# Will this change to a Trainium2 kernel pass its check?

The kernel runs 3 model parts in a row (ditl, santa, persimmon) on the 8 cores of one Trainium2 chip. It is written with Tile and Bass and kept as a source tree under src/, which a build step joins into one file. The check builds it, runs it in the instruction-level simulator with the race detector on, and compares the outputs with a reference. The source before the change passes.

## The change

~~~diff
--- a/src/common/norm.py
+++ b/src/common/norm.py
@@ -1,7 +1,7 @@
 from src.common.types import ADD, BF16, MUL, POW, SUB
 def stats(nc, s, x, work, i):
     return s.dve.up(nc.vector.bn_stats(out=work[:, 6 * i : 6 * i + 6], in_=x))
-def normalise(nc, s, out, x, work, groups, eps, minus_half, rows=slice(0, 128), between=None):
+def normalise(nc, s, out, x, work, groups, eps, minus_half, rows=slice(0, 128)):
     w, at = work[rows], 6 * groups
     nc.vector.wait_ge(s.dve.sem, s.dve.n)
     n = s.dve.up(nc.vector.bn_aggr(out=w[:, at : at + 2], in_=w[:, :at]))
@@ -10,8 +10,6 @@
     nc.gpsimd.wait_ge(s.dve.sem, n)
     r = w[:, at + 3 : at + 4]
     n = s.pool.up(nc.gpsimd.tensor_tensor(out=r, in0=w[:, at + 2 : at + 3], in1=minus_half[rows], op=POW))
-    if between:
-        between()
     nc.vector.wait_ge(s.pool.sem, n)
     return [s.dve.up(nc.vector.tensor_scalar(out=out[:, i * 512 : (i + 1) * 512], in0=part, scalar1=w[:, at : at + 1], scalar2=r, op0=SUB, op1=MUL))
             for i, part in enumerate(x)]
--- a/src/ditl/attention.py
+++ b/src/ditl/attention.py
@@ -2,7 +2,7 @@
 from src.common.section import section
 from src.common.types import BF16, MUL
 from src.ditl import config as cfg
-from src.ditl import qkv
+from src.ditl import mod, qkv
 def unit(env, m, g, h):
     nc, c, index = env.nc, env.consts, 2 * g + h
     lo, free = 64 * h, 64 - 64 * h
@@ -50,7 +50,12 @@
 def run(env, m):
     c = env.consts
     with section(env, "a_attention") as s:
-        Pipeline(env, s, cfg.SCALE).run([unit(env, m, g, h) for g in range(2) for h in range(2)], lambda: qkv.last(env, m, s))
+        ps, late = env.arena.bank(7), []
+        early = {
+            (0, 2): lambda: late.append(mod.partial(env, m, s, 1, ps[:, 264:296], ps[:, 296:424])) or next(late[0]),
+            (0, 4): lambda: next(late[0], None),
+        }
+        Pipeline(env, s, cfg.SCALE).run([unit(env, m, g, h) for g in range(2) for h in range(2)], lambda: qkv.last(env, m, s), early)
         s.free(s.pe, m.q, m.k, m.v, m.pt, m.mw, m.mixq, c.ident, *env.arena.banks(*range(8)))
         s.free(s.dve, m.q, m.mw, m.rec, m.mixq, c.blocks, *env.arena.banks(*range(8)))
         s.free(s.act, m.pt, *env.arena.banks(*range(8)))
--- a/src/ditl/layer.py
+++ b/src/ditl/layer.py
@@ -19,7 +19,6 @@
     for name in ("b_mod", "b_up"):
         pack.load(nc.sync, name, env.ins["ditl_" + name])
     bias.load(nc.sync, m.brow, [env.ins[name][:] for name in ("ditl_b_o", "ditl_b_down")])
-    weights.mod(env, 1)
     return pack
 def attention_half(env):
     nc, tc = env.nc, env.tc
@@ -39,17 +38,17 @@
         qkv.fold(env, m, 1)
         pack.turn(nc, env.arena.bank(7), c.ident)
         pack.out(nc, m.bmod[:], "b_mod", "b_up")
-        mod.compute(env, m, 1, 0)
-        exchange.gather(cc, 3, m.z1[:], m.part1[:], "R i f -> S R (i f)")
-        warm.up(env, 5, 7, 1)
+        warm.up(env, 8, 7)
         qkv.first(env, m)
         consts.build_sums(env)
         qkv.second(env, m)
         env.stream.hold()
+        weights.mod(env, 1)
         weights.out(env)
         weights.up(env, range(0, 8))
         mod.load_gates(env, m)
         attention.run(env, m)
+        exchange.gather(cc, 3, m.z1[:], m.part1[:], "R i f -> S R (i f)")
         for g, mix in enumerate((m.mix0, m.mix1)):
             exchange.scatter(cc, 4, m.mixes[:, :, g, :], mix[:], "R p (S i) -> S p R i", wait=g == 1, acquire=m.mixes[:])
         mod.columns(env, m, 1)
--- a/src/ditl/ln.py
+++ b/src/ditl/ln.py
@@ -8,17 +8,17 @@
     with section(env, "a_ln1") as s:
         for i in range(2):
             norm.stats(nc, s, m.x[:, i * 512 : (i + 1) * 512], m.work, i)
-        part = mod.partial(env, m, s, 0)
-        ready = norm.normalise(nc, s, m.xn[:], norm.chunks(m.x), m.work, 2, cfg.EPS, c.minus_half, between=lambda: next(part))[-1]
-        next(part, None)
+        ready = norm.normalise(nc, s, m.xn[:], norm.chunks(m.x), m.work, 2, cfg.EPS, c.minus_half)[-1]
+        for _ in mod.partial(env, m, s, 0, a.bank(0), a.bank(1)[:, 0:128]):
+            pass
         one, two = norm.turn(nc, s, norm.places(env, 2, 8), [m.xn[:, k:1024:8] for k in range(8)], c.ident[:], [ready] * 2)
         for i, (eng, up, n, lo, hi, copy) in enumerate(((nc.vector, s.dve, one, 0, 5, nc.vector.tensor_copy), (nc.scalar, s.act, two, 5, 8, nc.scalar.copy))):
             eng.wait_ge(s.pe.sem, n)
             src = a.bank(2 + i).bitcast(BF16)[:, 0 : (hi - lo) * 128].rearrange("p (k g i) -> p g k i", k=hi - lo, g=2)
             up.up(copy(m.xt[:, :, lo:hi, :], src))
-        s.free(s.dve, m.x, m.xn, m.work, m.xt, c.minus_half, *a.banks(2))
+        s.free(s.dve, m.x, m.xn, m.work, m.xt, c.minus_half, *a.banks(0, 2))
         s.free(s.act, m.xt, *a.banks(2))
-        s.free(s.pe, c.ident, m.xn, *a.banks(2))
+        s.free(s.pe, c.ident, m.xn, *a.banks(0, 2))
         s.free(s.pool, m.work, c.minus_half)
 def second(env, m, s):
     nc, c = env.nc, env.consts
--- a/src/ditl/mod.py
+++ b/src/ditl/mod.py
@@ -16,23 +16,19 @@
     nc.vector.tensor_tensor(out=m.srow[:], in0=m.th[:], in1=m.cond[:], op=MUL)
     nc.tensor.matmul(ps, m.srow[:], c.ones[0:1, 0:1], start=True, stop=True)
     nc.vector.tensor_copy(m.sc[:], ps)
-def partial(env, m, s, part):
+def partial(env, m, s, part, ps, t):
     nc, c, n, w = env.nc, env.consts, TILES[part], env.stream.get(f"a_mod{part}")
-    ps, t, rows = env.arena.bank(0), env.arena.bank(1), (m.part0, m.part1)[part]
+    rows = (m.part0, m.part1)[part]
     for i in range(n):
         last = nc.tensor.matmul(ps[:, i : i + 1], w[:, i * 128 : (i + 1) * 128], m.sc[:], start=True, stop=True)
     nc.vector.wait_ge(s.pe.sem, s.pe.up(last))
     nc.tensor.wait_ge(s.dve.sem, s.dve.up(nc.vector.tensor_copy(m.own[:, 0:n], ps[:, 0:n])))
-    k = s.pe.up(nc.tensor.transpose(t[0:n, 0:128], m.own[:, 0:n], c.ident32[:]))
-    s.free(s.pe, w, m.sc, m.own, c.ident32, *env.arena.banks(0))
+    k = s.pe.up(nc.tensor.transpose(t[0:n], m.own[:, 0:n], c.ident32[:]))
+    s.free(s.pe, w, m.sc, m.own, c.ident32)
     yield
     nc.vector.wait_ge(s.pe.sem, k)
-    s.dve.up(nc.vector.tensor_copy(rows[:], t[0:n, 0:128]))
-    s.free(s.dve, m.own, rows, *env.arena.banks(0))
-def compute(env, m, part, which):
-    with section(env, f"a_mod{part}", which) as s:
-        for _ in partial(env, m, s, part):
-            pass
+    s.dve.up(nc.vector.tensor_copy(rows[:], t[0:n]))
+    s.free(s.dve, m.own, rows)
 def first_columns(env, m, s, ps):
     nc, c = env.nc, env.consts
     for h in range(2):
--- a/src/ditl/pipeline.py
+++ b/src/ditl/pipeline.py
@@ -38,7 +38,7 @@
             nc.vector.wait_ge(s.pe.sem, s.pe.up(last))
             unit.norm(s, self.out(k))
             self.late = (unit, self.out(k), s.dve.n) if unit.after else None
-    def run(self, units, early):
+    def run(self, units, early, steps):
         nc, s = self.nc, self.s
         for step in range(8):
             self.score(units, 0, step)
@@ -63,6 +63,8 @@
                 if before:
                     self.weigh(units, *before)
                 before = (k, j, self.freed[b])
+                if (k, j) in steps:
+                    steps[k, j]()
                 if j == 2 and self.late:
                     late, bank, count = self.late
                     late.after(s, bank, count)
~~~

## Review

Nothing has been printed yet besides the change. The change moves mod.partial for part 1 into the attention section and moves weights.mod(env, 1) later. Which files does src hold, and where do they lie?

~~~text
$ wc -l src/*
    1 src/NAME
  206 src/build.py
   28 src/common/arena.py
    6 src/common/bias.py
   15 src/common/columns.py
   57 src/common/consts.py
    9 src/common/env.py
   36 src/common/exchange.py
   18 src/common/groups.py
   28 src/common/norm.py
   26 src/common/section.py
   37 src/common/stream.py
   13 src/common/tokens.py
   14 src/common/types.py
   11 src/common/warm.py
    5 src/common/weights.py
   56 src/ditl/attention.py
    6 src/ditl/config.py
   41 src/ditl/ffn.py
   79 src/ditl/layer.py
   35 src/ditl/ln.py
   68 src/ditl/mod.py
   36 src/ditl/out.py
   72 src/ditl/pipeline.py
   47 src/ditl/plan.py
   93 src/ditl/qkv.py
   17 src/ditl/weights.py
   24 src/main.py
    5 src/persimmon/config.py
   22 src/persimmon/keys.py
   46 src/persimmon/layer.py
   22 src/persimmon/ln.py
   15 src/persimmon/out.py
   40 src/persimmon/plan.py
   25 src/persimmon/prepare.py
   23 src/persimmon/proj.py
   50 src/persimmon/rotate.py
   24 src/persimmon/scores.py
   25 src/persimmon/softmax.py
   51 src/persimmon/values.py
   13 src/persimmon/weights.py
   68 src/santa/attention.py
    5 src/santa/config.py
   63 src/santa/ffn.py
   39 src/santa/fold.py
  132 src/santa/layer.py
   37 src/santa/ln.py
   44 src/santa/out.py
   45 src/santa/plan.py
   54 src/santa/qkv.py
   14 src/santa/weights.py
   10 src/schedule.py
 1956 total
~~~

The listing shows the source files, among them src/ditl/layer.py with 79 lines. How does src/ditl/layer.py order the loads, the mod computation and the attention section before the change?

~~~text
$ cat -n src/ditl/layer.py | sed -n '1,79p'
1	from src.common import bias, columns, consts, exchange, tokens, warm
2	from src.common.types import ACT, ALL
3	from src.ditl import attention, ffn, ln, mod, out, plan, qkv, weights
4	from src.santa import weights as santa_weights
5	def start(env):
6	    nc, m = env.nc, env.ditl
7	    nc.scalar.preload_act_table(ACT.Tanh)
8	    runs = tokens.own_rows(env.ins["ditl_x"], env.pid)
9	    for i, eng in ((2, nc.scalar), (0, nc.sync), (1, nc.scalar), (3, nc.sync)):
10	        p, n, rows = runs[i]
11	        eng.dma_start(out=m.x[p : p + n, :], in_=rows)
12	        if i == 2:
13	            mod.load(env, m)
14	    weights.mod(env, 0)
15	    weights.qkv(env)
16	    mod.load_first(env, m)
17	    qkv.load(env, m)
18	    pack = columns.Pack(m.rows)
19	    for name in ("b_mod", "b_up"):
20	        pack.load(nc.sync, name, env.ins["ditl_" + name])
21	    bias.load(nc.sync, m.brow, [env.ins[name][:] for name in ("ditl_b_o", "ditl_b_down")])
22	    weights.mod(env, 1)
23	    return pack
24	def attention_half(env):
25	    nc, tc = env.nc, env.tc
26	    m = env.ditl = env.arena.table("a", plan.TABLE)
27	    nc.vector.memset(m.v[:], 1.0)
28	    landing = [m.z0[:], m.z1[:], m.xs0[:], m.xs1[:], m.mixes[:]]
29	    with tc.collective(replica_groups=ALL, shared_outs=landing, sems=5) as cc:
30	        pack = start(env)
31	        c = consts.build(env)
32	        mod.silu(env, m)
33	        ln.first(env, m)
34	        exchange.gather(cc, 0, m.z0[:], m.part0[:], "R i f -> S R (i f)")
35	        for g, xs in enumerate((m.xs0, m.xs1)):
36	            exchange.gather(cc, 1 + g, xs[:], m.xt[:, g], "R p k i -> S p R k i")
37	        consts.build_rest(env)
38	        qkv.prepare(env, m)
39	        qkv.fold(env, m, 1)
40	        pack.turn(nc, env.arena.bank(7), c.ident)
41	        pack.out(nc, m.bmod[:], "b_mod", "b_up")
42	        mod.compute(env, m, 1, 0)
43	        exchange.gather(cc, 3, m.z1[:], m.part1[:], "R i f -> S R (i f)")
44	        warm.up(env, 5, 7, 1)
45	        qkv.first(env, m)
46	        consts.build_sums(env)
47	        qkv.second(env, m)
48	        env.stream.hold()
49	        weights.out(env)
50	        weights.up(env, range(0, 8))
51	        mod.load_gates(env, m)
52	        attention.run(env, m)
53	        for g, mix in enumerate((m.mix0, m.mix1)):
54	            exchange.scatter(cc, 4, m.mixes[:, :, g, :], mix[:], "R p (S i) -> S p R i", wait=g == 1, acquire=m.mixes[:])
55	        mod.columns(env, m, 1)
56	        mod.gate(env, m, 0, 0)
57	        warm.up(env, 8, 7)
58	def feed_forward_half(env, load_next):
59	    m = env.ditl
60	    out.run(env, m)
61	    mod.gate(env, m, 1, 0)
62	    warm.up(env, 5, 7)
63	    out.norm_second(env, m)
64	    env.stream.hold()
65	    santa_weights.projections(env)
66	    weights.down(env, range(0, 2))
67	    load_next(env)
68	    ffn.up(env, m)
69	    weights.down(env, range(2, 8))
70	    ffn.down(env, m)
71	def finish(env, cc, slot):
72	    m = env.ditl
73	    exchange.to_core_0(env, cc, slot, [env.y0_all[r] for r in range(8)], m.y[:], env.y0_all[:, :, :])
74	def store(env, parts):
75	    if not parts:
76	        return
77	    with exchange.on_core_0(env):
78	        for p, n, rows in (tokens.all_rows(env.outs[0])[i] for i in parts):
79	            env.nc.sync.dma_start(out=rows.rearrange("i r f -> r i f"), in_=env.y0_all[:, p : p + n, :])
~~~

The listing shows src/ditl/pipeline.py with 72 lines, which the change gives a steps argument. In which order do its stages issue, and which PSUM banks and waits does each use?

~~~text
$ cat -n src/ditl/pipeline.py | sed -n '1,72p'
1	from src.common.types import ACT, AX, BF16, MAX
2	TURNED = slice(448, 512)
3	class Unit:
4	    def __init__(self, scores, maxima, turn, shift, keys, weigh, norm, after=None):
5	        self.scores, self.maxima, self.turn, self.shift = scores, maxima, turn, shift
6	        self.keys, self.weigh, self.norm, self.after = keys, weigh, norm, after
7	class Pipeline:
8	    def __init__(self, env, s, scale):
9	        self.env, self.nc, self.s, self.scale = env, env.nc, s, scale
10	        self.read, self.freed = [0, 0], [0, 0]
11	        self.tiles = self.copied = 0
12	        self.late = None
13	    def out(self, k):
14	        return self.env.arena.bank(6 + k % 2)
15	    def score(self, units, k, step):
16	        if k >= len(units):
17	            return
18	        nc, s, unit, i = self.nc, self.s, units[k], step // 2
19	        pair = self.env.arena.bank(2 * (i % 2), 2)
20	        if step % 2 == 0:
21	            nc.tensor.wait_ge(s.dve.sem, self.read[i % 2])
22	        last = unit.scores[i](pair, step % 2)
23	        if step % 2:
24	            nc.vector.wait_ge(s.pe.sem, s.pe.up(last))
25	            src, dst = unit.maxima[i](pair)
26	            self.read[i % 2] = self.maxed = s.dve.up(nc.vector.tensor_reduce(out=dst, in_=src, axis=AX, op=MAX, negate=True))
27	    def turn(self, unit, k):
28	        nc, s, t = self.nc, self.s, self.out(k)[:, TURNED].bitcast(BF16)
29	        nc.tensor.wait_ge(s.dve.sem, self.maxed)
30	        nc.tensor.wait_ge(s.act.sem, self.copied)
31	        nc.vector.wait_ge(s.pe.sem, s.pe.up(unit.turn(t)))
32	        self.ready = s.dve.up(unit.shift(t))
33	    def weigh(self, units, k, j, n):
34	        nc, s, unit = self.nc, self.s, units[k]
35	        nc.tensor.wait_ge(s.act.sem, n)
36	        last = unit.weigh(j, self.out(k))
37	        if j == 7:
38	            nc.vector.wait_ge(s.pe.sem, s.pe.up(last))
39	            unit.norm(s, self.out(k))
40	            self.late = (unit, self.out(k), s.dve.n) if unit.after else None
41	    def run(self, units, early):
42	        nc, s = self.nc, self.s
43	        for step in range(8):
44	            self.score(units, 0, step)
45	            if step == 3:
46	                early()
47	        self.turn(units[0], 0)
48	        for step in range(2):
49	            self.score(units, 1, step)
50	        before = None
51	        for k, unit in enumerate(units):
52	            nc.tensor.wait_ge(s.dve.sem, self.ready)
53	            for j in range(8):
54	                b = self.tiles % 2
55	                self.tiles += 1
56	                nc.tensor.wait_ge(s.act.sem, self.freed[b])
57	                last, src, dst = unit.keys[j](self.env.arena.bank(4 + b))
58	                nc.scalar.wait_ge(s.pe.sem, s.pe.up(last))
59	                self.freed[b] = s.act.up(nc.scalar.activation(dst, src, ACT.Exp, scale=self.scale))
60	                if j == 7 and k + 1 < len(units):
61	                    self.turn(units[k + 1], k + 1)
62	                self.score(units, k + 1 + (j > 5), (j + 2) % 8)
63	                if before:
64	                    self.weigh(units, *before)
65	                before = (k, j, self.freed[b])
66	                if j == 2 and self.late:
67	                    late, bank, count = self.late
68	                    late.after(s, bank, count)
69	                    self.late, self.copied = None, s.act.n
70	        self.weigh(units, *before)
71	        late, bank, count = self.late
72	        late.after(s, bank, count)
~~~

The listing shows src/ditl/attention.py with 56 lines, where the change adds the early steps on bank 7. Which columns of which banks do its own matmuls, transposes and copies use?

~~~text
$ cat -n src/ditl/attention.py | sed -n '1,56p'
1	from src.ditl.pipeline import Pipeline, Unit
2	from src.common.section import section
3	from src.common.types import BF16, MUL
4	from src.ditl import config as cfg
5	from src.ditl import qkv
6	def unit(env, m, g, h):
7	    nc, c, index = env.nc, env.consts, 2 * g + h
8	    lo, free = 64 * h, 64 - 64 * h
9	    queries = m.q[:, h, g].rearrange("p r i -> p (r i)")
10	    keys = m.k[:, h].rearrange("p g r i -> p (g r i)")
11	    def score(i):
12	        def f(pair, b):
13	            q = queries[:, i * 128 : (i + 1) * 128]
14	            return nc.tensor.matmul(pair[:, b, :], q, keys[:, b * 512 : (b + 1) * 512], start=True, stop=True)
15	        return f
16	    def maxima(i):
17	        return lambda pair: (pair.rearrange("p b f -> p (b f)"), m.mw[:, index, free + i : free + i + 1])
18	    def key(j):
19	        def f(bank):
20	            last = nc.tensor.matmul(bank, keys[:, j * 128 : (j + 1) * 128], queries, start=True, stop=True)
21	            return last, bank, m.pt[:, index % 2, j, :]
22	        return f
23	    def turn(t):
24	        return nc.tensor.transpose(t, m.mw[:, index, :], c.ident[:])
25	    def shift(t):
26	        out = queries[free : free + 64].rearrange("p (b f) -> p b f", b=4)
27	        src = t[free : free + 64].unsqueeze(1).broadcast_to([64, 4, 128])
28	        return nc.vector.tensor_tensor(out=out, in0=src, in1=c.blocks[free : free + 64], op=MUL)
29	    def weigh(j, bank):
30	        for i in range(4):
31	            last = nc.tensor.matmul(bank[:, 65 * i : 65 * i + 65], m.pt[:, index % 2, j, i * 128 : (i + 1) * 128], m.v[:, j, h, :],
32	                                    start=j == 0 and i == 0, stop=j == 7, skip_group_check=True)
33	        return last
34	    def norm(s, bank):
35	        out = bank[:, 0:260].rearrange("p (t f) -> p t f", t=4)
36	        rec = m.rec[:, index, :]
37	        n = s.dve.up(nc.vector.reciprocal(rec, out[:, :, 64]))
38	        nc.vector.wait_ge(s.dve.sem, n)
39	        s.dve.up(nc.vector.tensor_tensor(out=m.mixq[:, 4 * g : 4 * g + 4, lo : lo + 64], in0=out[:, :, 0:64],
40	                                         in1=rec.unsqueeze(2).broadcast_to([128, 4, 64]), op=MUL))
41	    def after(s, bank, n):
42	        t, mix = bank.bitcast(BF16)[:, 0:512], (m.mix0, m.mix1)[g]
43	        nc.tensor.wait_ge(s.dve.sem, n)
44	        for i in range(4):
45	            last = nc.tensor.transpose(t[:, i * 128 : (i + 1) * 128], m.mixq[:, 4 * g + i, :], c.ident[:])
46	        nc.scalar.wait_ge(s.pe.sem, s.pe.up(last))
47	        s.act.up(nc.scalar.copy(mix[:], t))
48	        s.free(s.act, mix)
49	    return Unit([score(i) for i in range(4)], [maxima(i) for i in range(4)], turn, shift, [key(j) for j in range(8)], weigh, norm, after if h else None)
50	def run(env, m):
51	    c = env.consts
52	    with section(env, "a_attention") as s:
53	        Pipeline(env, s, cfg.SCALE).run([unit(env, m, g, h) for g in range(2) for h in range(2)], lambda: qkv.last(env, m, s))
54	        s.free(s.pe, m.q, m.k, m.v, m.pt, m.mw, m.mixq, c.ident, *env.arena.banks(*range(8)))
55	        s.free(s.dve, m.q, m.mw, m.rec, m.mixq, c.blocks, *env.arena.banks(*range(8)))
56	        s.free(s.act, m.pt, *env.arena.banks(*range(8)))
~~~

Before the change mod.partial and ln.first both free banks that the arena's banks call returns; the change frees banks(0, 2) in ln.first and no banks in mod.partial. What does src/common/arena.py return for banks and bank, and how does it place tiles?

~~~text
$ cat -n src/common/arena.py | sed -n '1,28p'
1	from src.common.types import F32, KB, P
2	SLAB = 207 * KB
3	BANK = 512
4	class Arena:
5	    def __init__(self, nc, stack):
6	        self.nc = nc
7	        self.base = -(-nc.sbuf_base // 32) * 32
8	        self.slab = stack.enter_context(nc.sbuf_tensor("slab", [P, SLAB // 4], F32))
9	        assert nc.sbuf_base == self.base + SLAB
10	        pairs = [nc.alloc_psum_tensor(f"pair{i}", [P, 2, BANK], F32) for i in range(2)]
11	        self.psum = [pairs[0], pairs[0], pairs[1], pairs[1], *(nc.alloc_psum_tensor(f"bank{i}", [P, 1, BANK], F32) for i in range(4, 8))]
12	    def place(self, name, shape, dtype, at):
13	        size = 4 if dtype == F32 else 2
14	        for d in shape[1:]:
15	            size *= d
16	        assert at % 32 == 0 and at + size <= SLAB, (name, at, size)
17	        return self.nc.alloc_sbuf_tensor_at(name, list(shape), dtype, offset=self.base + at)
18	    def table(self, layer, rows):
19	        out = Table()
20	        for name, (shape, dtype, at) in rows.items():
21	            setattr(out, name, self.place(f"{layer}_{name}", shape, dtype, at))
22	        return out
23	    def bank(self, i, n=1):
24	        return self.psum[i][:, :, :] if n == 2 else self.psum[i][:, i % 2 if i < 4 else 0, :]
25	    def banks(self, *which):
26	        return list({id(self.psum[i]): self.psum[i] for i in which}.values())
27	class Table:
28	    pass
~~~

The change loads a_mod1 after env.stream.hold() in attention_half rather than before. How does src/common/stream.py place a loaded weight, and what does hold do?

~~~text
$ cat -n src/common/stream.py | sed -n '1,37p'
1	from src.common.types import BF16, KB
2	SLOT = 8 * KB
3	SLOTS = 12
4	RING = 104 * KB
5	CACHE = 80 * KB
6	class Stream:
7	    def __init__(self, env):
8	        self.env, self.loads = env, {}
9	        self.sems = [env.tc.alloc_semaphore(f"slot{i}") for i in range(SLOTS + 3)]
10	        self.gate, self.held, self.opened, self.passed = env.tc.alloc_semaphore("gate"), 0, 0, 0
11	        self.paused = env.tc.alloc_semaphore("paused")
12	    def hold(self):
13	        self.held += 1
14	    def pause(self):
15	        self.held += 1
16	        self.passed = self.held
17	        with self.env.tc.tile_critical(name="pause", done={(self.paused, 1): []}):
18	            self.env.nc.sync.wait_ge(self.gate, self.held)
19	            self.env.nc.sync.nop().then_inc(self.paused, 1)
20	    def go(self, engine):
21	        self.opened += 1
22	        engine.nop().then_inc(self.gate, 1)
23	    def load(self, name, shape, srcs, slot):
24	        at = RING + slot * SLOT if slot < SLOTS else CACHE + (slot - SLOTS) * SLOT
25	        t = self.env.arena.place(f"w_{name}", shape, BF16, at)
26	        parts, done, sem = srcs(t), {}, self.sems[slot]
27	        with self.env.tc.tile_critical(name=f"load_{name}", done=done):
28	            if self.passed < self.held:
29	                self.passed = self.held
30	                self.env.nc.sync.wait_ge(self.gate, self.held)
31	            for view, src in parts:
32	                self.env.nc.sync.dma_start(out=view, in_=src).then_inc(sem, 16)
33	            done[(sem, 16 * len(parts))] = [t[:]]
34	        self.loads[name] = t
35	        return t
36	    def get(self, name):
37	        return self.loads[name]
~~~

attention.run passes qkv.last as the callback that runs at step 3 and the section qkv.second precedes it. Which banks, engines and streamed weights does src/ditl/qkv.py use?

~~~text
$ cat -n src/ditl/qkv.py | sed -n '1,80p'
1	from src.common.section import section
2	from src.common.types import ACT, ADD, MUL
3	from src.ditl import mod
4	Q, K, V = range(3)
5	def load(env, m):
6	    for i, n in enumerate("qkv"):
7	        env.nc.sync.dma_start(out=m.b3[:, i, :], in_=env.ins[f"ditl_b_{n}"][:].unsqueeze(0))
8	def prepare(env, m):
9	    nc = env.nc
10	    for h, lo in ((0, 64), (1, 0)):
11	        nc.vector.memset(m.q[lo : lo + 64, h], 0.0)
12	        nc.vector.memset(m.k[lo : lo + 64, h], 1.0)
13	    nc.vector.memset(m.mw[:], 0.0)
14	def fold(env, m, which):
15	    nc, a, c, w = env.nc, env.arena, env.consts, env.stream.get("a_qkv")
16	    with section(env, "a_fold", which) as s:
17	        ps = a.bank(6)
18	        mod.first_columns(env, m, s, ps)
19	        ready = s.dve.n
20	        nc.scalar.wait_ge(s.dve.sem, ready)
21	        for k in range(8):
22	            scale = m.cols[:, k : k + 1]
23	            if k < 5:
24	                nc.vector.wait_ge(s.dve.sem, ready)
25	                s.dve.up(nc.vector.tensor_scalar(out=m.wf[:, :, k, :], in0=w[:, :, k, :], scalar1=scale, scalar2=None, op0=MUL))
26	            else:
27	                s.act.up(nc.scalar.activation(m.wf[:, :, k, :], w[:, :, k, :], ACT.Copy, scale=scale))
28	        nc.tensor.wait_ge(s.dve.sem, ready)
29	        for i in (Q, K):
30	            col = ps[:, 16 + i : 17 + i]
31	            for k in range(8):
32	                nc.tensor.matmul(col, w[:, i, k, :], m.sh[:, k : k + 1], start=k == 0, stop=False)
33	            nc.tensor.matmul(col, m.b3[0:1, i, :], c.ones[0:1, 0:1], start=False, stop=True)
34	        row = ps[0:1, 128:256]
35	        for k in range(8):
36	            nc.tensor.matmul(row, m.sh[:, k : k + 1], w[:, V, k, :], start=k == 0, stop=False)
37	        nc.vector.wait_ge(s.pe.sem, s.pe.up(nc.tensor.matmul(row, c.ones[0:1, 0:1], m.b3[0:1, V, :], start=False, stop=True)))
38	        s.dve.up(nc.vector.tensor_copy(m.qkb[:], ps[:, 16:18]))
39	        s.dve.up(nc.vector.tensor_copy(m.vrow[:], row))
40	        s.free(s.pe, w, m.z0, m.sh, m.b3, c.ones, *a.banks(6))
41	        s.free(s.dve, w, m.sh, m.cols, m.bm1, m.wf, m.qkb, m.vrow, *a.banks(6))
42	        s.free(s.act, w, m.cols, m.wf)
43	class Half:
44	    def __init__(self, env, m, s, g):
45	        self.env, self.m, self.s, self.g, self.nc, self.xs = env, m, s, g, env.nc, (m.xs0, m.xs1)[g]
46	    def turned(self, i, b, engines, go=False):
47	        nc, m, s, ps = self.nc, self.m, self.s, self.env.arena.bank(b)
48	        for k in range(8):
49	            last = nc.tensor.matmul(ps, m.wf[:, i, k, :], self.xs[:, :, k, :], start=k == 0, stop=k == 7)
50	            if go and k == 0:
51	                self.env.stream.go(nc.tensor)
52	        n = s.pe.up(last)
53	        for h, eng in enumerate(engines):
54	            rows = slice(64 * h, 64 * h + 64)
55	            out, src, bias = (m.q, m.k)[i][rows, h, self.g].rearrange("p r i -> p (r i)"), ps[rows], m.qkb[rows, i : i + 1]
56	            eng.wait_ge(s.pe.sem, n)
57	            if eng is nc.vector:
58	                s.dve.up(nc.vector.tensor_scalar_add(out, src, bias))
59	            else:
60	                s.act.up(nc.scalar.activation(out, src, ACT.Identity, bias=bias))
61	    def values(self, b):
62	        nc, m, s, c, ps = self.nc, self.m, self.s, self.env.consts, self.env.arena.bank(b)
63	        nc.tensor.matmul(ps.rearrange("p (j f) -> p j f", j=4), c.ones[0:1, :], m.vrow[:].unsqueeze(1).broadcast_to([1, 4, 128]), start=True, stop=False, skip_group_check=True)
64	        for j in range(4):
65	            for k in range(8):
66	                for r in range(2):
67	                    last = nc.tensor.matmul(ps[64 * r : 64 * r + 64, 128 * j : 128 * j + 128], self.xs[:, 2 * j + r, k, :], m.wf[:, V, k, :], start=False, stop=k == 7, skip_group_check=True)
68	        nc.scalar.wait_ge(s.pe.sem, s.pe.up(last))
69	        s.act.up(nc.scalar.copy(m.v[:, 4 * self.g : 4 * self.g + 4, :, 0:64], ps.rearrange("p (j h f) -> p j h f", j=4, h=2)))
70	def free(env, m, s, xs, banks, *turned):
71	    s.free(s.pe, m.wf, xs, m.vrow, env.consts.ones, *env.arena.banks(*banks))
72	    s.free(s.dve, m.qkb, *turned, *env.arena.banks(*banks))
73	    s.free(s.act, m.qkb, m.v, *turned, *env.arena.banks(*banks))
74	def first(env, m):
75	    nc = env.nc
76	    with section(env, "a_qkv0", 0) as s:
77	        half = Half(env, m, s, 0)
78	        half.turned(K, 0, (nc.vector, nc.scalar))
79	        half.turned(Q, 1, (nc.vector, nc.scalar))
80	        half.values(4)
~~~

Stream.load places a weight with a slot below 12 at RING plus slot times 8 KB. Which calls in src/ditl/weights.py share slot 1?

~~~text
$ cat -n src/ditl/weights.py | sed -n '1,17p'
1	from src.common.weights import tiled
2	def mod(env, part):
3	    cols = (slice(0, 2048), slice(2048, 6144))[part]
4	    env.stream.load(f"a_mod{part}", [128, cols.stop - cols.start], lambda t: [(t[:], env.ins["ditl_w_mod"][:, cols])], slot=part)
5	def rows(env, name, slots, js=None):
6	    for j in js if js is not None else range(len(slots)):
7	        env.stream.load(f"a_{name}{j}", [128, 4, 1024], lambda t, j=j: [(t[:], tiled(env.ins[f"ditl_w_{name}"], 4 * j, 4))], slot=slots[j])
8	def qkv(env):
9	    env.stream.load("a_qkv", [128, 3, 8, 128], lambda t: [(t[:, i], env.ins[f"ditl_w_{n}"].rearrange("(p k) c -> p k c", k=8)) for i, n in enumerate("qkv")], slot=2)
10	def out(env):
11	    rows(env, "o", (8, 9))
12	def up(env, js):
13	    for j in js:
14	        part = (512 * j, 512 * j + 512)
15	        env.stream.load(f"a_up{j}", [128, 8, 512], lambda t, part=part: [(t[:], tiled(env.ins["ditl_w_up"], 0, 8, part))], slot=(10, 11, 0, 1, 2, 3, 4, 5)[j])
16	def down(env, js):
17	    rows(env, "down", (6, 7, 10, 11, 0, 1, 2, 3), js)
~~~

Slot 1 holds a_mod1, 4096 BF16 columns, and a_up3, as line 15 gives it slot 1; in traced order a_up3 loads before attention reads a_mod1. The listing shows src/main.py and src/schedule.py. Does src/main.py set scheduling options or traced order that could move the load of a_up3 behind the attention section?

~~~text
$ cat -n src/main.py | sed -n '1,24p'
1	from contextlib import ExitStack
2	from concourse import mybir
3	from src.common.arena import Arena
4	from src.common.env import Env
5	from src.common.stream import Stream
6	from src import schedule
7	EIGHT = ("core_a", "core_b", "hbm")
8	def input_shard_spec():
9	    return {
10	        "ditl_w_mod": (EIGHT, None), "ditl_cond": (None, EIGHT),
11	        **{f"ditl_w_{n}": (None, EIGHT) for n in "qkv"}, **{f"ditl_b_{n}": (EIGHT,) for n in "qkv"},
12	        "santa_w_q": (None, EIGHT), "santa_b_q": (EIGHT,),
13	        "santa_w_up": (None, EIGHT), "santa_b_up": (EIGHT,), "santa_w_down": (EIGHT, None),
14	        **{f"persimmon_w_{n}": (None, EIGHT) for n in "qkvo"}, **{f"persimmon_b_{n}": (EIGHT,) for n in "qkvo"},
15	        "persimmon_k_past": (None, EIGHT, None, None), "persimmon_v_past": (None, EIGHT, None, None),
16	    }
17	def tile_stack_ditl_santa_persimmon_kernel(tc, ins, outs):
18	    nc, engines = tc.nc, mybir.EngineType
19	    with ExitStack() as stack:
20	        env = Env(tc, ins, outs, Arena(nc, stack))
21	        stack.enter_context(tc.manual_schedule(engines={engines.PE, engines.DVE, engines.Pool, engines.SP}))
22	        env.pid = nc.partition_id([engines.SP, engines.Activation])
23	        env.stream = Stream(env)
24	        schedule.run(env)
~~~

The lines of src/ditl/qkv.py ended at 80 and showed stream.go inside Half.turned. Which of second and last passes go, and which banks do they use beside bank 7?

~~~text
$ cat -n src/ditl/qkv.py | sed -n '74,93p'
74	def first(env, m):
75	    nc = env.nc
76	    with section(env, "a_qkv0", 0) as s:
77	        half = Half(env, m, s, 0)
78	        half.turned(K, 0, (nc.vector, nc.scalar))
79	        half.turned(Q, 1, (nc.vector, nc.scalar))
80	        half.values(4)
81	        free(env, m, s, m.xs0, (0, 4), m.q, m.k)
82	def second(env, m):
83	    nc = env.nc
84	    with section(env, "a_qkv1", 1) as s:
85	        half = Half(env, m, s, 1)
86	        half.turned(K, 5, (nc.vector, nc.scalar), go=True)
87	        half.values(6)
88	        free(env, m, s, m.xs1, (5, 6), m.k)
89	def last(env, m, s):
90	    half = Half(env, m, s, 1)
91	    half.turned(Q, 7, (env.nc.scalar, env.nc.scalar))
92	    s.free(s.pe, m.wf, m.xs1)
93	    s.free(s.act, m.qkb)
~~~

src/main.py line 21 enters tc.manual_schedule with the engines PE, DVE, Pool and SP. How do the docs pages describe raw tensors from alloc_sbuf_tensor_at or sbuf_tensor under Tile, whose later write overlaps a tensor that is read afterwards in traced order?

~~~text
$ grep -rnE 'sbuf_tensor|raw tensor|last use|same bytes|Deadlock detected' docs/trainium-docs/programming-models
(library or docs, not printed)
~~~

The grep pointed to docs/trainium-docs/programming-models/02-tile.md line 154: tensors that alloc_sbuf_tensor_at puts on shared bytes under different names count as aliases, and outside a critical section's body and at its edges Tile orders their uses as if they were overlapping uses of a single tensor. What do lines 146 to 172 add on which order, traced or lifetime, applies?

~~~text
$ cat -n docs/trainium-docs/programming-models/02-tile.md | sed -n '146,172p'
(library or docs, not printed)
~~~

Slot 1 is decided: a_mod1 takes 4096 BF16 columns, 8 KB, at 104 KB + 8 KB = 112 KB, and a_up3 takes 8 x 512 BF16, 8 KB, at the same address. What does the check report on the changed kernel?

## Verdict

1. The change loads a_mod1 after stream.hold() and reads it inside a_attention, at pipeline step (0, 2); step (0, 4) copies the transposed result to part1.
2. Slot 1: weights.py line 4 places a_mod1 there; line 15 gives a_up3 slot 1 as well. Stream.load (stream.py lines 24-25) puts both at 112 KB, each 8 KB.
3. Before, mod.compute (layer.py line 42) read a_mod1 ahead of weights.up (line 50). Now weights.up(range(0, 8)) is traced between the load of a_mod1 and attention.run (line 52).
4. Tensors that alloc_sbuf_tensor_at puts on shared bytes under different names count as aliases, and outside a critical section's body and at its edges Tile orders their uses as if they were overlapping uses of a single tensor (02-tile.md line 154). main.py line 21 names SP for manual_schedule, and weights.up is traced after weights.mod. The load of a_up3 thus follows that of a_mod1, and the attention section follows a_up3. The partial matmuls meet a_up3's bytes under the name a_mod1: likely a bad read, otherwise wrong values.
5. Bank 7: columns 264:296 and 296:424 lie apart from 0:260 (attention.py line 35) and 448:512 (pipeline.py line 2). qkv.last also uses bank 7 through its Q pass (qkv.py line 91); its ACT reads against the new matmuls were not worked through, open.
6. Deadlock: go stands in qkv.second (line 86), ahead of attention, so the gate opens; no cycle was found.
7. Open: the later part1 gather and the longer warm-up, weighed as minor.

Forecast: bad read.

## The check

~~~text
tile_stack_ditl_santa_persimmon.py: 50 modules, 1801 lines
E   concourse.bass_interp.WorkerFailure: Worker process crashed during simulation: 1 (exit code 1), 2 (exit code 1), 3 (exit code 1), 4 (exit code 1), 5 (exit code 1), 6 (exit code 1), 7 (exit code 1), 8 (exit code 1)
E   Worker 1 raised RuntimeError: Attempt to read data for sbuf tensor timed_kernel/w_a_mod1_556 (id: 68) accessed memory that's potentially conflicting with
E     - timed_kernel/w_a_up3_587 (debug: Some(OpDebugInfo(OpDebugInfoData { op_name: None, tensorizer_id: None, filename: Some("tile_stack_ditl_santa_persimmon.py"), lineno: Some(35), bass_funcname: Some("common_arena__Arena.place"), kernel_name: Some("test_tile_stack_ditl_santa_persimmon:timed_kernel"), 
E    [len(self.mem_ids) = 195]
E   caused by RuntimeError: in instruction I-688: OpDebugInfo(OpDebugInfoData { op_name: None, tensorizer_id: None, filename: Some("tile_stack_ditl_santa_persimmon.py"), lineno: Some(371), bass_funcname: Some("ditl_mod__partial"), kernel_name: Some("test_tile_stack_ditl_santa_persimmon:timed_kernel"), 
E   (The other workers' errors are in this exception's `raised`, and on stderr.)
1 failed
~~~

## Finding the cause

The output answers that the report names a_mod1 read where w_a_up3 wrote last. Slot 1 serves mod1 and up3; src/ditl/weights.py gives slots 6 and 7 to down alone, which layer.py traces after attention.run. Which lines of src place other tiles by arena.place, arena.table or slot?

~~~text
$ grep -rnE '\.place\(|\.table\(|slot=|slots|RING|CACHE|KB' src
src/ditl/layer.py:25:    m = env.ditl = env.arena.table("a", plan.TABLE)
src/ditl/plan.py:1:from src.common.types import BF16, F32, KB
src/ditl/plan.py:2:A = 4 * KB
src/ditl/plan.py:5:    "x1": ([128, 1024], F32, A + 2 * KB),
src/ditl/plan.py:6:    "xn": ([128, 1024], BF16, A + 6 * KB),
src/ditl/plan.py:7:    "work": ([128, 64], F32, A + 8 * KB),
src/ditl/plan.py:8:    "own": ([128, 32], F32, A + 8 * KB + 256),
src/ditl/plan.py:9:    "cond": ([1, 128], BF16, A + 40 * KB),
src/ditl/plan.py:10:    "th": ([1, 128], F32, A + 41 * KB),
src/ditl/plan.py:11:    "srow": ([1, 128], BF16, A + 42 * KB),
src/ditl/plan.py:12:    "sc": ([128, 1], BF16, A + 8 * KB + 448),
src/ditl/plan.py:13:    "cols": ([128, 48], F32, A + 8 * KB + 480),
src/ditl/plan.py:14:    "bmod": ([128, 80], F32, A + 8 * KB + 672),
src/ditl/plan.py:15:    "rows": ([80, 128], BF16, A + 9 * KB + 32),
src/ditl/plan.py:16:    "part0": ([16, 128], BF16, A + 9 * KB + 288),
src/ditl/plan.py:17:    "part1": ([32, 128], BF16, A + 9 * KB + 544),
src/ditl/plan.py:18:    "y": ([128, 1024], BF16, A + 10 * KB),
src/ditl/plan.py:19:    "pt": ([128, 2, 8, 512], BF16, A + 12 * KB),
src/ditl/plan.py:20:    "xs0": ([128, 8, 8, 64], BF16, A + 12 * KB),
src/ditl/plan.py:21:    "xs1": ([128, 8, 8, 64], BF16, A + 20 * KB),
src/ditl/plan.py:22:    "hid": ([128, 32, 128], BF16, A + 28 * KB),
src/ditl/plan.py:23:    "wf": ([128, 3, 8, 128], BF16, A + 28 * KB),
src/ditl/plan.py:24:    "xt": ([128, 2, 8, 64], BF16, A + 34 * KB),
src/ditl/plan.py:25:    "sh": ([128, 8], BF16, A + 36 * KB),
src/ditl/plan.py:26:    "bm1": ([128, 2, 8], BF16, A + 36 * KB + 32),
src/ditl/plan.py:27:    "qkb": ([128, 2], F32, A + 36 * KB + 64),
src/ditl/plan.py:28:    "b3": ([1, 3, 128], BF16, A + 36 * KB + 128),
src/ditl/plan.py:29:    "vrow": ([1, 128], BF16, A + 36 * KB + 896),
src/ditl/plan.py:30:    "brow": ([128, 1024], BF16, A + 76 * KB),
src/ditl/plan.py:31:    "q": ([128, 2, 2, 8, 64], BF16, A + 44 * KB),
src/ditl/plan.py:32:    "k": ([128, 2, 2, 8, 64], BF16, A + 48 * KB),
src/ditl/plan.py:33:    "v": ([128, 8, 2, 65], BF16, A + 52 * KB),
src/ditl/plan.py:34:    "mw": ([128, 4, 128], BF16, A + 54 * KB + 256),
src/ditl/plan.py:35:    "mixq": ([128, 8, 128], BF16, A + 55 * KB + 256),
src/ditl/plan.py:36:    "rec": ([128, 4, 4], F32, A + 57 * KB + 256),
src/ditl/plan.py:37:    "mix0": ([128, 512], BF16, A + 58 * KB),
src/ditl/plan.py:38:    "mix1": ([128, 512], BF16, A + 59 * KB),
src/ditl/plan.py:39:    "mixes": ([128, 8, 2, 64], BF16, A + 60 * KB),
src/ditl/plan.py:40:    "h2": ([128, 8, 128], BF16, A + 62 * KB),
src/ditl/plan.py:41:    "gate0": ([128, 1024], F32, A + 68 * KB),
(138 lines in all)
~~~

A change of slot is one cure, so tiles placed by offset near 152 KB matter. At which offsets do the santa and persimmon plans and the constants lie?

~~~text
$ grep -rnE KB src/common/consts.py
(nothing)
~~~

A cure may instead move loads behind attention.run, so the order on SP counts. What does the changed src/ditl/layer.py hold in attention_half and feed_forward_half now?

~~~text
$ cat -n src/ditl/layer.py | sed -n '30,70p'
30	        c = consts.build(env)
31	        mod.silu(env, m)
32	        ln.first(env, m)
33	        exchange.gather(cc, 0, m.z0[:], m.part0[:], "R i f -> S R (i f)")
34	        for g, xs in enumerate((m.xs0, m.xs1)):
35	            exchange.gather(cc, 1 + g, xs[:], m.xt[:, g], "R p k i -> S p R k i")
36	        consts.build_rest(env)
37	        qkv.prepare(env, m)
38	        qkv.fold(env, m, 1)
39	        pack.turn(nc, env.arena.bank(7), c.ident)
40	        pack.out(nc, m.bmod[:], "b_mod", "b_up")
41	        warm.up(env, 8, 7)
42	        qkv.first(env, m)
43	        consts.build_sums(env)
44	        qkv.second(env, m)
45	        env.stream.hold()
46	        weights.mod(env, 1)
47	        weights.out(env)
48	        weights.up(env, range(0, 8))
49	        mod.load_gates(env, m)
50	        attention.run(env, m)
51	        exchange.gather(cc, 3, m.z1[:], m.part1[:], "R i f -> S R (i f)")
52	        for g, mix in enumerate((m.mix0, m.mix1)):
53	            exchange.scatter(cc, 4, m.mixes[:, :, g, :], mix[:], "R p (S i) -> S p R i", wait=g == 1, acquire=m.mixes[:])
54	        mod.columns(env, m, 1)
55	        mod.gate(env, m, 0, 0)
56	        warm.up(env, 8, 7)
57	def feed_forward_half(env, load_next):
58	    m = env.ditl
59	    out.run(env, m)
60	    mod.gate(env, m, 1, 0)
61	    warm.up(env, 5, 7)
62	    out.norm_second(env, m)
63	    env.stream.hold()
64	    santa_weights.projections(env)
65	    weights.down(env, range(0, 2))
66	    load_next(env)
67	    ffn.up(env, m)
68	    weights.down(env, range(2, 8))
69	    ffn.down(env, m)
70	def finish(env, cc, slot):
~~~

Grep showed 40 of 138 lines, all in src/ditl, so the other tiles remain unseen; layer.py line 46 to 50 show mod, out, up, gates, attention. Which slots do src/santa/weights.py, src/santa/layer.py, src/persimmon and src/common name?

~~~text
$ grep -rnE '\.place\(|\.table\(|slot=|slots\[|alloc_sbuf' src
src/ditl/layer.py:25:    m = env.ditl = env.arena.table("a", plan.TABLE)
src/ditl/weights.py:4:    env.stream.load(f"a_mod{part}", [128, cols.stop - cols.start], lambda t: [(t[:], env.ins["ditl_w_mod"][:, cols])], slot=part)
src/ditl/weights.py:7:        env.stream.load(f"a_{name}{j}", [128, 4, 1024], lambda t, j=j: [(t[:], tiled(env.ins[f"ditl_w_{name}"], 4 * j, 4))], slot=slots[j])
src/ditl/weights.py:9:    env.stream.load("a_qkv", [128, 3, 8, 128], lambda t: [(t[:, i], env.ins[f"ditl_w_{n}"].rearrange("(p k) c -> p k c", k=8)) for i, n in enumerate("qkv")], slot=2)
src/ditl/weights.py:15:        env.stream.load(f"a_up{j}", [128, 8, 512], lambda t, part=part: [(t[:], tiled(env.ins["ditl_w_up"], 0, 8, part))], slot=(10, 11, 0, 1, 2, 3, 4, 5)[j])
src/common/arena.py:17:        return self.nc.alloc_sbuf_tensor_at(name, list(shape), dtype, offset=self.base + at)
src/common/arena.py:21:            setattr(out, name, self.place(f"{layer}_{name}", shape, dtype, at))
src/common/stream.py:25:        t = self.env.arena.place(f"w_{name}", shape, BF16, at)
src/common/consts.py:23:    nc, c = env.nc, env.arena.table("const", TABLE)
src/santa/layer.py:8:    env.santa = env.arena.table("b", plan.TABLE)
src/santa/weights.py:4:    load("b_kv", [128, 2, 2, 8, 128], lambda t: [(t[:, i], ins[n].rearrange("(h p k) c -> p h k c", **shape)) for i, n in enumerate(("santa_w_k", "santa_w_v"))], slot=8)
src/santa/weights.py:5:    load("b_q", [128, 2, 8, 256], lambda t: [(t[:], ins["santa_w_q"].rearrange("(h p k) c -> p h k c", **shape))], slot=9)
src/santa/weights.py:8:        env.stream.load(f"b_o{j}", [128, 2, 2048], lambda t, j=j: [(t[:], tiled(env.ins["santa_w_o"], 2 * j, 2))], slot=4 + j)
src/santa/weights.py:11:        env.stream.load(f"b_up{j}", [128, 4, 1024], lambda t, j=j: [(t[:], tiled(env.ins["santa_w_up"], 4 * j, 4))], slot=j)
src/santa/weights.py:14:        env.stream.load(f"b_down{j}", [128, 2, 2048], lambda t, j=j: [(t[:], tiled(env.ins["santa_w_down"], 2 * j, 2))], slot=4 + j)
src/persimmon/layer.py:5:    m = env.persimmon = env.arena.table("c", plan.TABLE)
src/persimmon/layer.py:33:    turns.place(env, m)
src/persimmon/weights.py:4:        env.stream.load(f"c_k{j}", [128, 8, 512], lambda t, j=j: [(t[:], w[:, 8 * j : 8 * j + 8, :])], slot=12 + j)
src/persimmon/weights.py:8:        env.stream.load(f"c_v{j}", [128, 8, 512], lambda t, j=j: [(t[:], w[:, 8 * j : 8 * j + 8, :])], slot=8 + j)
src/persimmon/weights.py:11:    env.stream.load(f"c_w{n}", [128, 16, 256], lambda t: [(t[:], env.ins[f"persimmon_w_{n}"].rearrange("(p k) c -> p k c", k=16))], slot=9 + i)
src/persimmon/weights.py:13:    env.stream.load("c_o", [128, 16, 256], lambda t: [(t[:], env.ins["persimmon_w_o"].rearrange("(k p) c -> p k c", p=128))], slot=11)
~~~

Slot 6 lies at 104 KB + 6 x 8 KB = 152 KB and ends at 160 KB. Which offsets do the plan files and the common files set with KB in santa, and do any reach that range?

~~~text
$ grep -rnE 'KB|slot' src/common
src/common/arena.py:1:from src.common.types import F32, KB, P
src/common/arena.py:2:SLAB = 207 * KB
src/common/stream.py:1:from src.common.types import BF16, KB
src/common/stream.py:2:SLOT = 8 * KB
src/common/stream.py:4:RING = 104 * KB
src/common/stream.py:5:CACHE = 80 * KB
src/common/stream.py:9:        self.sems = [env.tc.alloc_semaphore(f"slot{i}") for i in range(SLOTS + 3)]
src/common/stream.py:23:    def load(self, name, shape, srcs, slot):
src/common/stream.py:24:        at = RING + slot * SLOT if slot < SLOTS else CACHE + (slot - SLOTS) * SLOT
src/common/stream.py:26:        parts, done, sem = srcs(t), {}, self.sems[slot]
src/common/exchange.py:7:def _land(cc, slot, inc, wait, acquire, sources=()):
src/common/exchange.py:8:    key = (id(cc), slot)
src/common/exchange.py:11:        cc.wait_inc(cc.sems[slot], Due.total.pop(key), acquire=[acquire], acquire_for_writing=list(sources))
src/common/exchange.py:12:def gather(cc, slot, dst, src, pattern, wait=True, acquire=None):
src/common/exchange.py:13:    inc = cc.remote_dma_broadcast_einops(dst, src, remote_sem=cc.sems[slot], repeat=pattern)
src/common/exchange.py:14:    _land(cc, slot, inc, wait, dst if acquire is None else acquire)
src/common/exchange.py:15:def scatter(cc, slot, dst, src, pattern, wait=True, acquire=None, **sizes):
src/common/exchange.py:16:    inc = cc.remote_dma_broadcast_einops(dst, src, remote_sem=cc.sems[slot], rearrange=pattern, sizes=sizes or None)
src/common/exchange.py:17:    _land(cc, slot, inc, wait, dst if acquire is None else acquire)
src/common/exchange.py:18:def to_core_0(env, cc, slot, dst, src, whole):
src/common/exchange.py:23:        cc.remote_dma(dst[rank], src, remote_sem=cc.sems[slot], pid=to.peer_pid, routing_id=to.peer_routing_id, dma_engine_mask=to.peer_dma_mask)
src/common/exchange.py:25:            cc.wait_inc(cc.sems[slot], sum(p.peer_dma_mask.bit_count() for p in peers), acquire=[whole])
src/common/exchange.py:26:def from_core_7(env, cc, slot, dst, src):
src/common/exchange.py:31:            cc.remote_dma(dst, src(r), remote_sem=cc.sems[slot], pid=to.peer_pid, routing_id=to.peer_routing_id, dma_engine_mask=to.peer_dma_mask)
src/common/exchange.py:32:        cc.wait_inc(cc.sems[slot], peers[rank].peer_dma_mask.bit_count(), acquire=[dst])
src/common/types.py:14:KB = 1024
~~~

Line 17 of src/ditl/weights.py gives slot 6 to a_down0, and the grep over src shows slot=4 + j for santa's b_o and b_down, which is slot 6 at j = 2; slots 6 and 7 go unused by a_o and a_up. The offsets of the constants remain unseen. Where does src/common/consts.py place its tiles, and does one reach 152 to 160 KB?

~~~text
$ cat -n src/common/consts.py | sed -n '1,57p'
1	from concourse import mybir
2	from src.common.types import ADD, AX, BF16, F32, P, POW
3	TABLE = {
4	    "ident": ([P, P], BF16, 0),
5	    "ones": ([P, P], BF16, 256),
6	    "blocks": ([P, 4, P], BF16, 512),
7	    "causal": ([P, P], BF16, 1536),
8	    "causal_t": ([P, P], BF16, 1792),
9	    "ident32": ([P, P], F32, 2048),
10	    "ones32": ([P, P], F32, 2560),
11	    "minus_half": ([P, 1], F32, 3072),
12	    "sixteen": ([P, 16], F32, 3104),
13	    "fold": ([P, 3, 48], BF16, 3168),
14	    "eight": ([P, 8], F32, 3456),
15	    "first8": ([P, 8], BF16, 3488),
16	    "stack": ([P, 64], BF16, 3520),
17	    "pairs": ([48, 24], F32, 3648),
18	    "unused": ([P, 1], F32, 3776),
19	    "parity": ([48, 2], F32, 3744),
20	}
21	NEG = -(2.0**100)
22	def build(env):
23	    nc, c = env.nc, env.arena.table("const", TABLE)
24	    env.consts = c
25	    pick, eq = nc.gpsimd.affine_select, mybir.AluOpType.is_equal
26	    nc.gpsimd.memset(c.ones32[:], 1.0)
27	    pick(out=c.ident32[:], in_=c.ones32[:], pattern=[[-1, P]], compare_op=eq, fill=0.0, base=0, channel_multiplier=1)
28	    nc.gpsimd.memset(c.ones[:], 1.0)
29	    pick(out=c.ident[:], in_=c.ones[:], pattern=[[-1, P]], compare_op=eq, fill=0.0, base=0, channel_multiplier=1)
30	    nc.gpsimd.memset(c.minus_half[:], -0.5)
31	    return c
32	def build_rest(env):
33	    nc, c = env.nc, env.consts
34	    pick, eq, ge = nc.gpsimd.affine_select, mybir.AluOpType.is_equal, mybir.AluOpType.is_ge
35	    for b in range(4):
36	        for lo in (0, 64):
37	            pick(out=c.blocks[lo : lo + 64, b, :], in_=c.ones[lo : lo + 64, :], pattern=[[0, P]], compare_op=eq, fill=0.0, base=-b, channel_multiplier=1)
38	    for mask, step in ((c.causal, 1), (c.causal_t, -1)):
39	        nc.gpsimd.memset(mask[:], 0.0)
40	        pick(out=mask[:], in_=mask[:], pattern=[[step, P]], compare_op=ge, fill=NEG, base=0, channel_multiplier=-step)
41	    nc.gpsimd.memset(c.fold[:], 0.0)
42	    ready_pool(env)
43	def ready_pool(env, rows=slice(0, P)):
44	    c = env.consts
45	    env.nc.gpsimd.tensor_tensor(out=c.unused[rows], in0=c.ones32[rows, 0:1], in1=c.minus_half[rows], op=POW)
46	def build_sums(env):
47	    nc, c = env.nc, env.consts
48	    add = lambda out, in_: nc.vector.tensor_reduce(out=out, in_=in_, axis=AX, op=ADD)
49	    add(c.sixteen[:], c.ident32[:].rearrange("p (r i) -> p i r", i=16))
50	    for t in range(3):
51	        nc.vector.tensor_copy(c.fold[:, t, 16 * t : 16 * t + 16], c.sixteen[:])
52	    add(c.eight[:], c.ident32[:].rearrange("p (r i) -> p r i", i=16))
53	    nc.vector.tensor_copy(c.first8[:], c.ident[:, 0:128:16])
54	    for lo in (0, 64):
55	        nc.vector.tensor_copy(c.stack[lo : lo + 64, :], c.ident[lo : lo + 64, lo : lo + 64])
56	    add(c.pairs[:], c.ident32[0:48, 0:48].rearrange("p (g b) -> p g b", b=2))
57	    add(c.parity[:], c.ident32[0:48, 0:48].rearrange("p (g b) -> p b g", b=2))
~~~

Santa's and persimmon's plans lie on the same slab. Which of their tiles lie at 152 to 160 KB, and can their accesses be traced before attention.run?

~~~text
$ grep -rnE '^[A-Z]+ = |KB|, at|1[0-9][0-9]' src/santa/plan.py
1:from src.common.types import BF16, F32, KB
2:A = 4 * KB
3:T = A + 196 * KB
4:TABLE = {
5:    "wf": ([128, 8, 512], BF16, A + 44 * KB),
6:    "ga": ([128, 2, 2, 8], BF16, A + 58 * KB + 512),
7:    "ga32": ([128, 2, 2, 8], F32, A + 58 * KB + 576),
8:    "fold": ([128, 2, 256], F32, A + 59 * KB),
9:    "rows": ([44, 128], BF16, A + 96 * KB),
10:    "cols": ([128, 44], F32, T + 6688),
11:    "bias": ([128, 4], F32, T + 6880),
12:    "work": ([128, 64], F32, A + 8 * KB),
13:    "brow": ([128, 1024], BF16, A),
14:    "xn": ([128, 1024], BF16, A + 6 * KB),
15:    "xt": ([128, 2, 8, 48], BF16, A + 40 * KB),
16:    "xs0": ([128, 8, 8, 48], BF16, A + 12 * KB),
17:    "xs1": ([128, 8, 8, 48], BF16, A + 18 * KB),
18:    "kv": ([128, 2, 96], BF16, A + 42 * KB),
19:    "kvs": ([128, 8, 2, 96], BF16, A + 24 * KB),
20:    "q": ([128, 2, 768], BF16, A + 28 * KB),
21:    "kt": ([128, 768], BF16, A + 31 * KB),
22:    "vt": ([128, 768], BF16, A + 32 * KB + 512),
23:    "v": ([128, 6, 128], BF16, A + 34 * KB),
24:    "mixes": ([128, 8, 2, 128], BF16, A + 36 * KB),
25:    "p": ([128, 3, 768], BF16, A + 44 * KB),
26:    "pt": ([128, 2, 768], BF16, A + 49 * KB),
27:    "mixq": ([128, 2, 128], BF16, A + 52 * KB),
28:    "nm": ([128, 12], F32, A + 52 * KB + 512),
29:    "sums": ([128, 12], F32, A + 52 * KB + 576),
30:    "rec": ([128, 12], F32, A + 52 * KB + 640),
31:    "mix0": ([128, 2, 384], BF16, A + 64 * KB),
32:    "mix1": ([128, 2, 384], BF16, A + 65 * KB + 512),
33:    "x1": ([128, 2048], F32, A + 12 * KB),
34:    "xn2": ([128, 2048], BF16, A + 20 * KB),
35:    "h2": ([128, 2, 16, 48], BF16, A + 24 * KB),
36:    "h2s1": ([128, 8, 16, 48], BF16, A + 40 * KB),
37:    "h2s0": ([128, 8, 16, 48], BF16, A + 52 * KB),
38:    "hid0": ([128, 8, 384], BF16, A + 28 * KB),
39:    "hid1": ([128, 8, 384], BF16, A + 34 * KB),
40:    "part0": ([128, 3, 512], BF16, A + 20 * KB),
(44 lines in all)
~~~

The lines of consts.py place the constants below 4 KB, and the printed rows of the santa plan give no offset inside 152 to 160 KB; persimmon's plan and the last santa rows were not printed. Slot 6 goes to a_down0 and to santa loads. Does the check pass once a_mod1 is loaded into slot 6?

The message names a read of w_a_mod1 in ditl_mod partial that finds bytes of w_a_up3. Both weights lie in slot 1: src/ditl/weights.py line 4 uses slot=part with part 1, and line 15 gives j = 3 slot 1, so Stream.load puts both at 104 KB + 8 KB = 112 KB. In the changed src/ditl/layer.py, line 46 loads a_mod1, line 48 loads a_up3 over it, and line 50 starts attention, where partial reads a_mod1. The change set this off by moving that read from ahead of weights.up into the attention steps. Slot 6 is free in this stretch: a_o uses 8 and 9, a_up uses 10, 11 and 0 to 5, and a_down0 takes slot 6 only at line 65, after attention.

~~~diff
--- a/src/ditl/weights.py
+++ b/src/ditl/weights.py
@@ -1,7 +1,7 @@
 from src.common.weights import tiled
 def mod(env, part):
     cols = (slice(0, 2048), slice(2048, 6144))[part]
-    env.stream.load(f"a_mod{part}", [128, cols.stop - cols.start], lambda t: [(t[:], env.ins["ditl_w_mod"][:, cols])], slot=part)
+    env.stream.load(f"a_mod{part}", [128, cols.stop - cols.start], lambda t: [(t[:], env.ins["ditl_w_mod"][:, cols])], slot=(0, 6)[part])
 def rows(env, name, slots, js=None):
     for j in js if js is not None else range(len(slots)):
         env.stream.load(f"a_{name}{j}", [128, 4, 1024], lambda t, j=j: [(t[:], tiled(env.ins[f"ditl_w_{name}"], 4 * j, 4))], slot=slots[j])
~~~

The check likely passes: a_mod1 keeps its bytes at 152 KB until the attention section has read them, a_down0 waits for that use, and the a_up prefetch keeps its place on SP. A remaining risk is an unseen order on bank 7 between qkv.last and the new matmuls.

~~~text
tile_stack_ditl_santa_persimmon.py: 50 modules, 1801 lines
Relative error of output 0 in the simulator: 2.409e-03
Relative error of output 1 in the simulator: 4.772e-03
Relative error of output 2 in the simulator: 5.071e-03
1 passed
~~~

## Why

The change moves the matmuls that read a_mod1 from mod.compute, ahead of weights.up in src/ditl/layer.py, into attention.run, traced after weights.up. In src/ditl/weights.py a_mod1 and a_up3 both had slot 1, so Stream.load placed them at one address. The load of a_up3 came between the load of a_mod1 and the matmuls in mod.partial, and the run stopped at a read of w_a_mod1 potentially conflicting with w_a_up3. The patch altered only the slot of a_mod1, from 1 to 6, and the check passed, which isolates the shared slot.

Here the read of a_mod1 failed with another weight's load into its slot traced between its own load and the read, and held with the next such load traced after the read: a_up3 before the change, a_down0 in the passing version.

Read before the verdict: src/ditl/layer.py:1-79, src/ditl/pipeline.py:1-72, src/ditl/attention.py:1-56, src/common/arena.py:1-28, src/common/stream.py:1-37, src/ditl/qkv.py:1-80, src/ditl/weights.py:1-17, src/main.py:1-24, src/ditl/qkv.py:74-93, docs/trainium-docs/programming-models/02-tile.md:146-172.
